# Will this change to a Trainium2 kernel pass its check?

The kernel runs 3 model parts in a row (falcon3, mt5d, qwen306) on the 8 cores of one Trainium2 chip. It is written with Tile and Bass and kept as a source tree under src/, which a build step joins into one file. The check builds it, runs it in the instruction-level simulator with the race detector on, and compares the outputs with a reference. The source before the change passes.

## The change

~~~diff
--- a/src/common/consts.py
+++ b/src/common/consts.py
@@ -30,8 +30,8 @@
         self.rows = take("rows", [R + 2, 256], BF16)
         self.cols = take("cols", [128, 4, R + 2], F32)
         self.table = k.nc.inline_tensor(per_core_table(), "t_core")
-        self.all = (self.gap, self.ident_f, self.ident, self.ones_f, self.ones, self.causal, self.turn, self.pair,
-                    self.key_at, self.eps, self.rows, self.cols)
+        self.first = (self.gap, self.ident_f, self.ident, self.ones_f, self.ones, self.causal, self.pair, self.key_at, self.eps)
+        self.second = (self.gap, self.ident_f, self.ident, self.ones_f, self.causal, self.turn, self.pair, self.rows, self.cols)
         self.at, at = {}, 0
         for name, n in ROWS:
             self.at[name] = (at, at + n)
--- a/src/common/exchange.py
+++ b/src/common/exchange.py
@@ -21,6 +21,14 @@
         self.send(dst, src, block, repeat=pattern)
     def scatter(self, dst, src, pattern, block=False):
         self.send(dst, src, block, rearrange=pattern)
+    def to_pair(self, dst, slot, src):
+        sem = self.free.pop(0)
+        for arm in self.tc.SwitchCoreId([mybir.EngineType.Pool], n=ARMS):
+            rank = arm.logical % 8
+            for target in (rank, rank ^ 1):
+                to = core_of(arm, target)
+                self.cc.remote_dma(slot(rank % 2), src, remote_sem=sem, pid=to.pnc, routing_id=to.rid, dma_engine_mask=route(arm, rank, target))
+            self.cc.wait_inc(sem, sum(route(arm, r, rank).bit_count() for r in (rank, rank ^ 1)), acquire=[dst])
     def to_first(self, dst, slot, src):
         sem = self.free.pop(0)
         for arm in self.tc.SwitchCoreId([mybir.EngineType.Pool], n=ARMS):
--- a/src/common/shards.py
+++ b/src/common/shards.py
@@ -1,10 +1,9 @@
 ALL = ("core_a", "core_b", "hbm")
-KV = ("core_a", "core_b")
 QUARTER = ("core_b", "hbm")
 HALF = ("core_a",)
 def spec():
     falcon3 = {
-        "falcon3_w_q": (None, ALL), "falcon3_w_k": (None, KV), "falcon3_w_v": (None, KV),
+        "falcon3_w_q": (None, ALL), "falcon3_w_k": (None, ALL), "falcon3_w_v": (None, ALL),
         "falcon3_w_o": (None, ALL), "falcon3_g_m": (ALL,),
         "falcon3_w_gate": (None, ALL), "falcon3_w_up": (None, ALL), "falcon3_w_down": (ALL, None),
     }
--- a/src/falcon3/attention.py
+++ b/src/falcon3/attention.py
@@ -34,7 +34,7 @@
     o = k.bank[4 + t]
     for d in range(2):
         for j in range(t + 1):
-            mm = k.pe.matmul(o[:, 128 * d:128 * d + 128], p.v[:, j, d::2], p.pT[t][:, j, :], start=j == 0, stop=j == t)
+            mm = k.pe.matmul(o[:, 128 * d:128 * d + 128], p.v[:, j, 128 * d:128 * d + 128], p.pT[t][:, j, :], start=j == 0, stop=j == t)
     k.A.wait(k.P.up(mm))
     return k.A.up(k.act.copy(p.mix[t][:], o[:, 0:256]))
 def start(k):
@@ -47,7 +47,7 @@
     k.section.finish(mixed(k, 0, p.rows[0]), p.mix[0])
     k.section.uses("P", p.p[0], p.pT[0])
     k.section.finish(p.rows[1], p.p[1])
-    k.section.uses("VA", *k.bank[0:3], k.bank[4], k.bank[6], k.bank[7])
+    k.section.uses("VA", *k.bank[0:3], k.bank[4])
 def second(k):
     p = k.f
     k.section.finish(mixed(k, 1, p.rows[1]), p.mix[1])
--- a/src/falcon3/front.py
+++ b/src/falcon3/front.py
@@ -56,57 +56,69 @@
         for t in range(2):
             last = k.dve.tensor_tensor(out[:, t::2], b[:, 256 * i + 128 * t:256 * i + 128 * t + 128], p.rbc[:, t::2], ALU.mult)
     p.turn_ready = k.V.up(last)
-def project(k, name, bank, h):
+def project_q(k, h):
     p = k.f
-    w = getattr(p, "w" + name)
-    k.P.wait(p.w_in[name][h])
+    k.P.wait(p.w_in["q"][h])
     for j in range(8 * h, 8 * h + 8):
-        k.P.wait(p.xT_in[j // 4])
         for m in range(2):
-            mm = k.pe.matmul(k.bank[bank][:, 256 * m:256 * m + 256], w[:, j, 128 * m:128 * m + 128], p.xT[:, j, :],
+            mm = k.pe.matmul(k.bank[4][:, 256 * m:256 * m + 256], p.wq[:, j, 128 * m:128 * m + 128], p.xT[:, j, :],
                              start=j == 0 and m == 0, stop=j == 15, skip_group_check=True)
     return k.P.up(mm)
-def project_v(k, h):
+def halves(k):
     p = k.f
-    k.P.wait(p.w_in["v"][h])
-    for j in range(8 * h, 8 * h + 8):
+    for j in range(16):
+        k.P.wait(p.w_in["k"][j // 8], p.xT_in[j // 4])
+        mm = k.pe.matmul(k.bank[5][:, 0:256], p.wk[:, j, :], p.xT[:, j, :], start=j == 0, stop=j == 15)
+    k.V.wait(k.P.up(mm))
+    k.section.finish(k.V.up(k.dve.tensor_copy(p.k_half[:], k.bank[5][:, 0:256])), p.k_half, k.bank[5])
+    for j in range(16):
+        k.P.wait(p.w_in["v"][j // 8])
         for t in range(2):
-            mm = k.pe.matmul(k.bank[6][:, 256 * t:256 * t + 256], p.xT[:, j, 128 * t:128 * t + 128], p.wv[:, j, :],
+            mm = k.pe.matmul(k.bank[6][:, 128 * t:128 * t + 128], p.xT[:, j, 128 * t:128 * t + 128], p.wv[:, j, :],
                              start=j == 0 and t == 0, stop=j == 15, skip_group_check=True)
-    return k.P.up(mm)
-def turn(k, bank, out, full):
+    k.A.wait(k.P.up(mm))
+    k.section.finish(k.A.up(k.act.copy(p.v_half[:], k.bank[6][:, 0:256])), p.v_half, k.bank[6])
+def send_halves(k):
     p = k.f
-    b = k.bank[bank][:].rearrange("p (h n) -> p h n", h=2)
+    for name in "kv":
+        dst, src = getattr(p, name + "_pair"), getattr(p, name + "_half")
+        k.x.to_pair(dst[:], lambda i: dst[:, i, :], src[:])
+def turn(k, src, out, full):
+    p = k.f
     k.V.wait(full, p.turn_ready)
-    k.dve.tensor_tensor(p.t1[:], b, p.cos[:].unsqueeze(1).to_broadcast([128, 2, 256]), ALU.mult)
-    both = k.V.up(k.dve.tensor_tensor(p.t2[:], b, p.sin[:].unsqueeze(1).to_broadcast([128, 2, 256]), ALU.mult))
+    k.dve.tensor_tensor(p.t1[:], src, p.cos[:].unsqueeze(1).to_broadcast([128, 2, 256]), ALU.mult)
+    both = k.V.up(k.dve.tensor_tensor(p.t2[:], src, p.sin[:].unsqueeze(1).to_broadcast([128, 2, 256]), ALU.mult))
     k.V.wait(both)
     k.dve.tensor_tensor(out[:, 0, :], p.t1[:, 0, :], p.t2[:, 1, :], ALU.subtract)
     done = k.V.up(k.dve.tensor_tensor(out[:, 1, :], p.t1[:, 1, :], p.t2[:, 0, :], ALU.add))
     k.V.wait(done)
     return done
-def run(k, between):
-    p = k.f
+def first(k):
+    p, s = k.f, k.section
     warm(k, 7, 5)
     transpose_x(k)
     token_factors(k)
-    project(k, "q", 4, 0)
-    project(k, "k", 5, 0)
-    q = project(k, "q", 4, 1)
+    halves(k)
+    s.uses("P", p.x_rows, p.wk, p.wv, p.xT)
+    s.uses("VA", p.x_rows, p.small, p.junk, *k.bank[0:4], k.bank[7])
+def second(k):
+    p, s = k.f, k.section
+    project_q(k, 0)
     turn_tables(k)
-    k.c.turn_cols(k, k.bank[0], p.xT_in[0])
-    kk = project(k, "k", 5, 1)
-    p.q_in = turn(k, 4, p.q, q)
-    p.k_in = turn(k, 5, p.k, kk)
-    project_v(k, 0)
-    between(k)
-    k.A.wait(project_v(k, 1))
+    k.c.turn_cols(k, k.bank[0], None)
+    q = project_q(k, 1)
+    p.q_in = turn(k, k.bank[4][:].rearrange("p (h n) -> p h n", h=2), p.q, q)
+    s.uses("P", p.xT, p.wq, p.diag, p.cos_rows, p.sin_rows)
+    s.uses("VA", p.small, p.rbc, p.t1, p.t2, p.cos, p.sin, p.q, k.bank[2], k.bank[3], k.bank[4], k.bank[7])
+def third(k):
+    p, s = k.f, k.section
+    p.k_in = turn(k, p.k_pair[:], p.k, None)
+    v = p.v_pair[:].rearrange("p d (t n) -> p t d n", t=2)
     for t in range(2):
-        v = k.act.activation(p.v[:, t, :], k.bank[6][:, 256 * t:256 * t + 256], ACT.Copy, scale=p.small[:, t:t + 1])
-    p.v_in = k.A.up(v)
-    s = k.section
-    s.finish(p.k_in, k.bank[5])
-    s.finish(p.v_in, p.v)
-    s.uses("P", p.x_rows, p.xT, p.wq, p.wk, p.wv, p.diag, p.cos_rows, p.sin_rows, p.q, p.k)
-    s.uses("VA", p.x_rows, p.small, p.rbc, p.t1, p.t2, p.cos, p.sin, p.junk)
+        last = k.act.activation(p.v[:, t, :].rearrange("p (d n) -> p d n", d=2), v[:, t], ACT.Copy, scale=p.small[:, t:t + 1])
+    p.v_in = k.A.up(last)
+    s.finish(p.v_in, p.v, p.v_pair)
+    s.uses("V", p.k_pair, p.t1, p.t2, p.cos, p.sin)
+    s.uses("P", p.k, p.q)
+    s.uses("VA", p.small)
 
--- a/src/falcon3/load.py
+++ b/src/falcon3/load.py
@@ -9,12 +9,11 @@
 def qkv(k):
     p = k.f
     p.w_in = {"q": [], "k": [], "v": []}
-    for names in ("qk", "v"):
+    for n in "kvq":
         for h in range(2):
-            for n in names:
-                w = getattr(p, "w" + n)
-                src = k.ins["falcon3_w_" + n].rearrange("(p kt) n -> p kt n", kt=16)
-                p.w_in[n].append(k.w.load(w, w[:, 8 * h:8 * h + 8, :], src[:, 8 * h:8 * h + 8, :]))
+            w = getattr(p, "w" + n)
+            src = k.ins["falcon3_w_" + n].rearrange("(p kt) n -> p kt n", kt=16)
+            p.w_in[n].append(k.w.load(w, w[:, 8 * h:8 * h + 8, :], src[:, 8 * h:8 * h + 8, :]))
 def gain(k):
     p, b = k.f, k.batch[0]
     b.load(p.gain_raw, p.gain_raw[:], k.ins["falcon3_g_a"].rearrange("(p kt) -> p kt", p=128))
@@ -27,8 +26,9 @@
         b.load(dst, dst[:], k.ins[name].rearrange("(p t) d -> p t d", t=2))
 def wo(k):
     w = k.f.wo
+    src = k.ins["falcon3_w_o"].rearrange("(k p) n -> p k n", p=128)
     for h in range(2):
-        k.w.load(w, *paired(k, w[:, 8 * h:8 * h + 8, :], "falcon3_w_o", 4 * h, 4 * h + 4))
+        k.w.load(w, w[:, 8 * h:8 * h + 8, :], src[:, 8 * h:8 * h + 8, :])
 def gate_up(k, group, which="gate up"):
     p = k.f
     for n in which.split():
--- a/src/falcon3/plan.py
+++ b/src/falcon3/plan.py
@@ -8,7 +8,7 @@
         A = a.region("A")
         self.x_rows = A.take("f_x_rows", [128, 2, 2048], BF16, EARLY)
         self.xT = A.take("f_xT", [128, 16, 256], BF16, EARLY)
-        self.wq, self.wk, self.wv = (A.take(f"f_w{n}", [128, 16, 256], BF16, EARLY) for n in "qkv")
+        self.wq, self.wk, self.wv = (A.take(f"f_w{n}", [128, 16, 256 if n == "q" else 128], BF16, EARLY) for n in "qkv")
         self.wo = A.take("f_wo", [128, 16, 256], BF16, (F_FRONT, F_WO2))
         B = a.region("B0"), a.region("B1")
         self.gate, self.up = ([r.take(f"f_{n}{g}", [128, 4, 1024], BF16, (F_FRONT, F_FFN)) for g in range(4)] for r, n in zip(B, ("gate", "up")))
@@ -18,6 +18,11 @@
         self.x1_all = [E.take(f"f_x1_all{t}", [128, 8, 256], BF16, (F_WO, F_FFN2)) for t in range(2)]
         self.x1_own = E.take("f_x1_own", [128, 8, 64], BF16, (F_WO2, M_SELF))
         self.ssq_all = E.take("f_ssq_all", [8, 256], F32, (F_WO, F_FFN))
+        P = a.region("E", 16, 2)
+        self.k_pair = P.take("f_k_pair", [128, 2, 256], BF16, EARLY)
+        self.v_pair = P.take("f_v_pair", [128, 2, 256], BF16, EARLY)
+        P = a.region("S", 17, 1)
+        self.k_half, self.v_half = (P.take(f"f_{n}_half", [128, 256], BF16, EARLY) for n in "kv")
         E = a.region("E", 0)
         self.part_in = [E.take(f"f_part_in{i}", [128, 8, n], BF16, (F_DOWN, M_SELF)) for i, n in enumerate((192, 320))]
         E = a.region("E", 8)
--- a/src/schedule.py
+++ b/src/schedule.py
@@ -25,11 +25,21 @@
         load.wo(k)
         load.gate_up(k, 0)
         k.c.make_rest(k)
-        front.run(k, attention.start)
+        front.first(k)
+        k.section.uses("PVAG", *k.c.first)
+    front.send_halves(k)
+    with Section(k):
+        front.second(k)
+        k.c.make_rest(k)
+        k.section.uses("PVA", *k.c.second)
+    with Section(k):
+        front.third(k)
+        attention.start(k)
         front.own_x(k)
         warm(k, 7, 2)
         attention.first(k)
-        k.section.uses("PVAG", *k.c.all)
+        k.section.uses("P", p.x_rows, k.c.ident)
+        k.section.uses("V", k.c.causal)
     attention.send(k, 0)
     with Section(k):
         attention.second(k)
@@ -173,8 +183,8 @@
     m.norm = Columns(k, 6, 32, 768, m.sq, m.hg, m.r)
     q.norm = Columns(k, 8, 16, 1024, q.sq, q.hg, q.r)
     k.turner = cache.Turner(k)
-    into = (*f.mix_all, *f.x1_all, f.ssq_all, f.x1_own, *f.part_in, m.k_all, *m.v_all, m.ck_all, m.cv_all, m.h_all, m.part_in, m.next_in, q.sum1, q.sum2)
-    k.x = Exchange(k, 22, [t[:] for t in into] + [t[:, :] for t in (k.y0_all, k.y1_all, k.tail_all)])
+    into = (f.k_pair, f.v_pair, *f.mix_all, *f.x1_all, f.ssq_all, f.x1_own, *f.part_in, m.k_all, *m.v_all, m.ck_all, m.cv_all, m.h_all, m.part_in, m.next_in, q.sum1, q.sum2)
+    k.x = Exchange(k, 24, [t[:] for t in into] + [t[:, :] for t in (k.y0_all, k.y1_all, k.tail_all)])
     with tc.manual_schedule():
         falcon3(k)
         mt5d(k)
~~~

## Review

The diff splits front.run into three sections in src/schedule.py, adds a second call of k.c.make_rest(k) and replaces k.c.all by k.c.first and k.c.second. Which constants does src/common/consts.py write, and with which waits?

~~~text
$ cat -n src/common/consts.py | sed -n '1,80p'
1	import numpy as np
2	from src.common.arena import BF16, F32
3	from src.common.kernel import ALU, ds
4	from src.common.stages import END, F_FRONT
5	NEG = -1.0e30
6	LIFE = (F_FRONT, END)
7	EPS = 1.0e-6
8	ROWS = (("falcon3_g_m", 1), ("mt5d_g_a", 3), ("mt5d_g_c", 3), ("mt5d_g_m", 3), ("qwen306_g_a", 4), ("qwen306_g_m", 4))
9	R = 18
10	def per_core_table():
11	    t = np.zeros((8, 128, 2), np.float32)
12	    for c in range(8):
13	        t[c, :, 0] = 24 * c + np.arange(128) % 32
14	        t[c, :, 1] = float(c == 0)
15	    return t
16	class Consts:
17	    def __init__(self, k):
18	        region = k.arena.region("K")
19	        take = lambda name, shape, dtype: region.take("c_" + name, shape, dtype, LIFE)
20	        self.gap = take("gap", [128, 128], F32)
21	        self.ident_f, self.ident = take("ident_f", [128, 128], F32), take("ident", [128, 128], BF16)
22	        self.ones_f, self.ones = take("ones_f", [128, 128], F32), take("ones", [128, 128], BF16)
23	        self.causal = take("causal", [128, 256], F32)
24	        self.turn = take("turn", [128, 128], F32)
25	        self.pair = take("pair", [128, 16], F32)
26	        self.zero = take("zero", [128, 512], BF16)
27	        self.core = take("core", [128, 2], F32)
28	        self.key_at = take("key_at", [128, 192], F32)
29	        self.eps = take("eps", [128, 1], F32)
30	        self.rows = take("rows", [R + 2, 256], BF16)
31	        self.cols = take("cols", [128, 4, R + 2], F32)
32	        self.table = k.nc.inline_tensor(per_core_table(), "t_core")
33	        self.all = (self.gap, self.ident_f, self.ident, self.ones_f, self.ones, self.causal, self.turn, self.pair,
34	                    self.key_at, self.eps, self.rows, self.cols)
35	        self.at, at = {}, 0
36	        for name, n in ROWS:
37	            self.at[name] = (at, at + n)
38	            at += n
39	    def col(self, name):
40	        lo, hi = self.at[name]
41	        return self.cols[:, 0:2, lo:hi].rearrange("p m r -> p r m")
42	    def head(self, i, j):
43	        return self.cols[:, 2 + j, R + i:R + i + 1]
44	    def load(self, k):
45	        b, ins = k.batch[1], k.ins
46	        for name, n in ROWS:
47	            lo, hi = self.at[name]
48	            b.load(self.rows, self.rows[lo:hi, :], ins[name].rearrange("(r n) -> r n", r=n))
49	        for j, (gain, part) in enumerate((("qwen306_g_qn", "qwen306_cos"), ("qwen306_g_kn", "qwen306_sin"))):
50	            b.load(self.rows, self.rows[R:R + 1, 128 * j:128 * j + 128], ins[gain].rearrange("(r n) -> r n", r=1))
51	            for h in (0, 64):
52	                b.load(self.rows, self.rows[R + 1:R + 2, 128 * j + h:128 * j + h + 64], ins[part][:, :])
53	        self.rows_in = b.close()
54	    def load_core(self, k):
55	        b = k.batch[2]
56	        b.load(self.core, self.core[:], self.table[ds(k.pool.partition_id(), 1), :, :].rearrange("c p n -> (c p) n"))
57	        self.core_in = b.close()
58	    def make(self, k):
59	        line, g, v = k.G, k.pool, k.dve
60	        gap = line.up(g.iota(self.gap[:], [[1, 128]], base=0, channel_multiplier=-1, allow_small_or_imprecise_dtypes=True))
61	        k.V.wait(gap)
62	        v.tensor_scalar(self.ident[:], self.gap[:], 0.0, None, ALU.is_equal)
63	        self.ident_in = k.V.up(v.tensor_scalar(self.ident_f[:], self.gap[:], 0.0, None, ALU.is_equal))
64	        self.zero_in = line.up(g.memset(self.zero[:], 0.0))
65	        g.memset(self.ones_f[:], 1.0)
66	        g.memset(self.ones[:], 1.0)
67	        self.ones_in = line.up(g.memset(self.eps[:], EPS))
68	        g.memset(self.causal[:, 0:128], 0.0)
69	        self.iotas = line.up(g.iota(self.key_at[:], [[1, 192]], base=0, channel_multiplier=0, allow_small_or_imprecise_dtypes=True))
70	        for q in range(4):
71	            rows = self.pair[32 * q:32 * q + 32, :]
72	            k.G.wait(self.iotas)
73	            self.iotas = line.up(g.iota(rows, [[-2, 16]], base=8 * q, channel_multiplier=1, allow_small_or_imprecise_dtypes=True))
74	    def turn_cols(self, k, bank, free):
75	        k.P.wait(self.rows_in, self.ident_in, free)
76	        b, n = bank.bitcast(BF16), R + 2
77	        views = (self.rows[:, 0::2], self.rows[:, 1::2], self.rows[:, 0:128], self.rows[:, 128:256])
78	        for i, view in enumerate(views):
79	            full = k.pe.transpose(b[:, n * i:n * i + n], view, self.ident[0:n, 0:n])
80	        k.V.wait(k.P.up(full))
~~~

Lines 1 to 80 show gap, ones, causal, key_at and pair written in make, and turn_cols waiting on the free argument, now None; make_rest lies below line 80 and was not shown. What does make_rest write after being called in both the first and second section, and what does it read?

~~~text
$ cat -n src/common/consts.py | sed -n '80,130p'
80	        k.V.wait(k.P.up(full))
81	        self.cols_in = k.V.up(k.dve.tensor_copy(self.cols[:], b[:, 0:4 * n].rearrange("p (i n) -> p i n", i=4)))
82	        k.section.uses("V", bank)
83	    def make_rest(self, k):
84	        v = k.dve
85	        k.V.wait(self.iotas)
86	        v.tensor_scalar(self.causal[:, 128:256], self.gap[:], 0.0, NEG, ALU.is_gt, ALU.mult)
87	        minus = k.V.up(v.tensor_scalar(self.turn[:], self.gap[:], -64.0, -1.0, ALU.is_equal, ALU.mult))
88	        k.V.wait(minus)
89	        v.scalar_tensor_tensor(self.turn[:], self.gap[:], 64.0, self.turn[:], ALU.is_equal, ALU.add)
90	        square = k.V.up(v.tensor_scalar(self.pair[:], self.pair[:], -0.5, None, ALU.add))
91	        k.V.wait(square)
92	        square = k.V.up(v.tensor_tensor(self.pair[:], self.pair[:], self.pair[:], ALU.mult))
93	        k.V.wait(square)
94	        self.rest_in = k.V.up(v.tensor_scalar(self.pair[:], self.pair[:], 0.3, NEG, ALU.is_gt, ALU.mult))
~~~

The diff rewrites the opening sections of src/schedule.py around front.first, front.second, front.third and k.c.make_rest, whose body starts after line 80 of src/common/consts.py. Which calls stand in those sections before the change, and what runs ahead of and after them?

~~~text
$ cat -n src/schedule.py | sed -n '1,66p'
1	from src.common.consts import Consts
2	from src.common.exchange import Exchange
3	from src.common.kernel import Kernel
4	from src.common.lines import Section
5	from src.common.norms import Columns
6	from src.common.warm import warm
7	from src.falcon3 import attention, down, ffn, front, load, plan, reduce, wo
8	from src.mt5d import attention as m_attention, cross, ffn as m_ffn, load as m_load, memory, out, plan as m_plan, qkv, reduce as m_reduce
9	from src.qwen306 import attention as q_attention, cache, ffn as q_ffn, load as q_load, plan as q_plan, qkv as q_qkv
10	LN_EXP, SILU, GELU = "natural_log_exp_and_others", "silu_and_others", "gelu_apprx_tanh_and_others"
11	def tables(k, name):
12	    k.act.preload_act_table_set(name)
13	def falcon3(k):
14	    p = k.f
15	    with Section(k):
16	        tables(k, LN_EXP)
17	        k.rank = k.pe.partition_id()
18	        load.x(k)
19	        k.c.make(k)
20	        load.gain(k)
21	        load.turn_rows(k)
22	        k.c.load(k)
23	        k.c.load_core(k)
24	        load.qkv(k)
25	        load.wo(k)
26	        load.gate_up(k, 0)
27	        k.c.make_rest(k)
28	        front.run(k, attention.start)
29	        front.own_x(k)
30	        warm(k, 7, 2)
31	        attention.first(k)
32	        k.section.uses("PVAG", *k.c.all)
33	    attention.send(k, 0)
34	    with Section(k):
35	        attention.second(k)
36	    attention.send(k, 1)
37	    with Section(k):
38	        warm(k, 4, 14)
39	    for t in range(2):
40	        with Section(k):
41	            if t == 0:
42	                k.w.hold_sent(p.mix[1])
43	                load.gate_up(k, 1, "gate")
44	            wo.run(k, t)
45	        wo.send(k, t)
46	    with Section(k):
47	        wo.squares(k)
48	        wo.residual(k)
49	        k.w.hold(warm(k, 4, 23))
50	        load.gate_up(k, 1, "up")
51	    wo.send_squares(k)
52	    wo.send_residual(k)
53	    with Section(k):
54	        ffn.start(k, 0)
55	    with Section(k):
56	        ffn.start(k, 1)
57	        k.w.depth = 6
58	        for group in (2, 3):
59	            load.gate_up(k, group)
60	        load.down(k)
61	        m_load.first(k, "kvq")
62	        m_load.memory(k)
63	        m_load.second(k)
64	        ffn.finish(k, lambda: tables(k, SILU))
65	        down.first(k)
66	        down.product(k, (4, 5))
~~~

Lines 90 to 94 of consts.py transform pair in place, so a second pass squares minus 1e30 into an F32 overflow; schedule.py keeps line 27 and the diff adds another make_rest. Does the library's simulator or verdict treat an intermediate infinity as an error, and in which files is that said?

~~~text
$ grep -rnE 'isfinite|isinf|isnan|[Nn]on-?finite|nan_check|check_nan|require_finite|NaN' lib/concourse
(library or docs, not printed)
~~~

The grep pointed to lib/concourse/bass_interp.py line 5033 and bass2jax.py line 3060, where a finite-value check is on by default in simulation. Does bass_interp.py show what it tests, outputs or inputs?

~~~text
$ grep -rnE 'require_finite|isfinite|isinf|nonfinite|non-finite' lib/concourse/bass_interp.py
(library or docs, not printed)
~~~

In bass_interp.py the flag is handed on at line 5137 and not tested there, so what it tests was not shown. Which library stub or page describes require_finite?

~~~text
$ grep -rnE 'require_finite: bool|[Nn]onfinite|[Nn]on-finite|is not finite|must be finite|finite (value|output|check)|(produces?|produced|writes?|wrote|read|holds?) (an? )?(inf|NaN|nan)|overflows' lib
(library or docs, not printed)
~~~

The stub bass_interp_rust.pyi describes NonfiniteError at line 169 and default-on require_finite flags at 976 and 986. Section comes from src/common/lines.py by schedule.py line 4. How do its finish, uses and waits treat a tick such as self.iotas, or None, after the section that raised it ended?

~~~text
$ cat -n src/common/lines.py | sed -n '1,80p'
1	class Counter:
2	    def __init__(self, k, name):
3	        self.sem, self.n, self.base = k.tc.alloc_semaphore(name), 0, 0
4	        k.counters.append(self)
5	    def up(self, ins, by=1):
6	        ins.then_inc(self.sem, by)
7	        self.n += by
8	        return self, self.n
9	class Line(Counter):
10	    def __init__(self, k, eng, name):
11	        super().__init__(k, name)
12	        self.eng, self.seen, self.name = eng, {}, name
13	    def wait(self, *marks):
14	        for m in marks:
15	            if m is None:
16	                continue
17	            who, n = m
18	            if n > who.base and n > self.seen.get(who, 0):
19	                self.eng.wait_ge(who.sem, n - who.base)
20	                self.seen[who] = n
21	class Section:
22	    def __init__(self, k):
23	        self.k, self.done, self.rest = k, {}, {}
24	    def __enter__(self):
25	        for c in self.k.counters:
26	            c.base = c.n
27	        self.body = self.k.tc.tile_critical(done=self.done)
28	        self.body.__enter__()
29	        self.k.section = self
30	        return self
31	    def finish(self, mark, *tensors):
32	        who, n = mark
33	        self.done.setdefault((who.sem, n - who.base), []).extend(t[:] for t in tensors)
34	    def uses(self, engines, *tensors):
35	        for t in tensors:
36	            self.rest.setdefault(id(t), (t, set()))[1].update(engines)
37	    def __exit__(self, *exc):
38	        if exc[0] is None:
39	            for c in self.k.counters:
40	                if c.n > c.base:
41	                    self.finish((c, c.n))
42	            for t, engines in self.rest.values():
43	                lines = [getattr(self.k, e) for e in engines]
44	                lines = [c for c in lines if c.n > c.base]
45	                assert lines, f"no engine of {engines} has a mark here: {t.name}"
46	                for c in lines:
47	                    self.finish((c, c.n), t)
48	        self.k.section = None
49	        return self.body.__exit__(*exc)
~~~

Section.finish and uses register tensors with a mark, and wait skips marks at or below base, so iotas and rows_in of the first section put no wait in the second; the section boundary must order them. What do the doc pages state about tile_critical and its done argument?

~~~text
$ grep -rnE 'tile_critical|done=|[Ff]inite|NaN|[Ii]nfinit|overflow' docs
(library or docs, not printed)
~~~

The grep pointed to docs/trainium-docs/programming-models/02-tile.md lines 118 to 160 for sections with done, including left-out tensors, which concerns turn: first's make_rest writes it while the tuple first omits it. What orders a later section's access to a tensor listed or left out, and does a left-out one merely delay?

~~~text
$ cat -n docs/trainium-docs/programming-models/02-tile.md | sed -n '116,166p'
(library or docs, not printed)
~~~

The page's line 160 shows that leaving turn out of first's done list costs drains and later accesses wait for all earlier work, so it stays ordered. Where do tiles share regions E and S with k_pair and k_half, and does src/ switch require_finite off?

~~~text
$ grep -rnE 'require_finite|rest_in|c\.turn\b|c\.pair|c\.zero|zero_in|c\.core\b|region\("[ES]|EARLY|F_FRONT|def region|self\.regions|"S"|"E"|"K"' src
src/qwen306/plan.py:22:        E = a.region("E", 0, 8)
src/qwen306/plan.py:46:        S = a.region("S", 8, 5)
src/qwen306/attention.py:15:    s2 = k.V.up(k.dve.tensor_tensor(p.s2[:], n[:, 0:16], c.pair[:], ALU.add))
src/qwen306/attention.py:17:    k.section.uses("V", p.s2, c.pair, n)
src/qwen306/qkv.py:46:    half = k.P.up(k.pe.matmul(r[:, 0:48], c.turn[:], p.u[:], start=True, stop=True))
src/qwen306/qkv.py:68:    k.section.uses("P", p.usq, p.v, p.qpad, p.qrow, c.turn, c.ones_f)
src/common/stages.py:1:F_FRONT, F_ATT, F_WO, F_WO2, F_FFN, F_FFN2, F_DOWN, F_DOWN2 = range(8)
src/common/warm.py:2:    k.P.wait(k.c.zero_in)
src/common/warm.py:4:        mm = k.pe.matmul(k.bank[bank][:], k.c.zero[:, 0:128], k.c.zero[:], start=True, stop=True)
src/common/warm.py:5:    k.section.uses("P", k.c.zero, k.bank[bank])
src/common/arena.py:3:REGIONS = {"K": 7, "A": 48, "B0": 32, "B1": 32, "C": 32, "D": 15, "E": 18, "S": 21, "X": 2.5}
src/common/arena.py:26:    def region(self, name, at=0.0, size=None):
src/common/consts.py:4:from src.common.stages import END, F_FRONT
src/common/consts.py:6:LIFE = (F_FRONT, END)
src/common/consts.py:18:        region = k.arena.region("K")
src/common/consts.py:64:        self.zero_in = line.up(g.memset(self.zero[:], 0.0))
src/common/consts.py:94:        self.rest_in = k.V.up(v.tensor_scalar(self.pair[:], self.pair[:], 0.3, NEG, ALU.is_gt, ALU.mult))
src/mt5d/plan.py:32:        S = a.region("S", 4, 4)
src/mt5d/plan.py:43:        S = a.region("S", 13, 8)
src/mt5d/plan.py:49:        S = a.region("S", 13, 8)
src/mt5d/plan.py:52:        E = a.region("E", 8, 8)
src/mt5d/ffn.py:31:        nxt = k.V.up(k.dve.scalar_tensor_tensor(p.next[:, 2 * u:2 * u + 2, :], x, k.c.core[:, 1:2], wide, ALU.mult, ALU.add))
src/mt5d/ffn.py:39:    k.section.uses("VA", *p.g, p.x, k.c.core, *k.bank[0:7])
src/mt5d/qkv.py:12:    k.dve.tensor_scalar(k.m.mask[:], c.key_at[:], c.core[:, 0:1], -1.0e30, ALU.is_gt, ALU.mult)
src/mt5d/qkv.py:13:    k.section.uses("V", k.m.mask, c.key_at, c.core)
src/falcon3/plan.py:2:from src.common.stages import F_ATT, F_DOWN, F_DOWN2, F_FFN, F_FFN2, F_FRONT, F_WO, F_WO2, M_QKV, M_SELF
src/falcon3/plan.py:3:EARLY = (F_FRONT, F_FRONT)
src/falcon3/plan.py:9:        self.x_rows = A.take("f_x_rows", [128, 2, 2048], BF16, EARLY)
src/falcon3/plan.py:10:        self.xT = A.take("f_xT", [128, 16, 256], BF16, EARLY)
src/falcon3/plan.py:11:        self.wq, self.wk, self.wv = (A.take(f"f_w{n}", [128, 16, 256], BF16, EARLY) for n in "qkv")
src/falcon3/plan.py:12:        self.wo = A.take("f_wo", [128, 16, 256], BF16, (F_FRONT, F_WO2))
src/falcon3/plan.py:14:        self.gate, self.up = ([r.take(f"f_{n}{g}", [128, 4, 1024], BF16, (F_FRONT, F_FFN)) for g in range(4)] for r, n in zip(B, ("gate", "up")))
src/falcon3/plan.py:15:        self.down = a.region("C").take("f_down", [128, 8, 2048], BF16, (F_FRONT, M_QKV))
src/falcon3/plan.py:16:        E = a.region("E")
src/falcon3/plan.py:21:        E = a.region("E", 0)
src/falcon3/plan.py:23:        E = a.region("E", 8)
src/falcon3/plan.py:25:        self.junk = a.region("E", 8).take("f_junk", [128, 2048], BF16, EARLY)
src/falcon3/plan.py:26:        S = a.region("S", 0, 8)
src/falcon3/plan.py:27:        self.q, self.k, self.v = (S.take(f"f_{n}", [128, 2, 256], BF16, (F_FRONT, F_ATT)) for n in "qkv")
src/falcon3/plan.py:29:        self.x_ownT = S.take("f_x_ownT", [128, 2, 256], BF16, (F_FRONT, F_WO2))
(54 lines in all)
~~~

The listing printed junk at E from 8, but stopped at 40 of 54 lines, so a switch for require_finite and the rest of S were not shown. Which tiles of src/falcon3/plan.py lie at S 17 to 18, or E 16 to 18, during F_FRONT?

~~~text
$ cat -n src/falcon3/plan.py | sed -n '1,60p'
1	from src.common.arena import BF16, F32
2	from src.common.stages import F_ATT, F_DOWN, F_DOWN2, F_FFN, F_FFN2, F_FRONT, F_WO, F_WO2, M_QKV, M_SELF
3	EARLY = (F_FRONT, F_FRONT)
4	class Plan:
5	    def __init__(self, a):
6	        self.tile_in = {}
7	        self.ffn_in = {}
8	        A = a.region("A")
9	        self.x_rows = A.take("f_x_rows", [128, 2, 2048], BF16, EARLY)
10	        self.xT = A.take("f_xT", [128, 16, 256], BF16, EARLY)
11	        self.wq, self.wk, self.wv = (A.take(f"f_w{n}", [128, 16, 256], BF16, EARLY) for n in "qkv")
12	        self.wo = A.take("f_wo", [128, 16, 256], BF16, (F_FRONT, F_WO2))
13	        B = a.region("B0"), a.region("B1")
14	        self.gate, self.up = ([r.take(f"f_{n}{g}", [128, 4, 1024], BF16, (F_FRONT, F_FFN)) for g in range(4)] for r, n in zip(B, ("gate", "up")))
15	        self.down = a.region("C").take("f_down", [128, 8, 2048], BF16, (F_FRONT, M_QKV))
16	        E = a.region("E")
17	        self.mix_all = [E.take(f"f_mix_all{t}", [128, 8, 256], BF16, (F_ATT, F_WO2)) for t in range(2)]
18	        self.x1_all = [E.take(f"f_x1_all{t}", [128, 8, 256], BF16, (F_WO, F_FFN2)) for t in range(2)]
19	        self.x1_own = E.take("f_x1_own", [128, 8, 64], BF16, (F_WO2, M_SELF))
20	        self.ssq_all = E.take("f_ssq_all", [8, 256], F32, (F_WO, F_FFN))
21	        E = a.region("E", 0)
22	        self.part_in = [E.take(f"f_part_in{i}", [128, 8, n], BF16, (F_DOWN, M_SELF)) for i, n in enumerate((192, 320))]
23	        E = a.region("E", 8)
24	        self.part = [E.take(f"f_part{i}", [128, 8, n], BF16, (F_DOWN, M_SELF)) for i, n in enumerate((192, 320))]
25	        self.junk = a.region("E", 8).take("f_junk", [128, 2048], BF16, EARLY)
26	        S = a.region("S", 0, 8)
27	        self.q, self.k, self.v = (S.take(f"f_{n}", [128, 2, 256], BF16, (F_FRONT, F_ATT)) for n in "qkv")
28	        self.mix = [S.take(f"f_mix{t}", [128, 256], BF16, (F_ATT, F_WO2)) for t in range(2)]
29	        self.x_ownT = S.take("f_x_ownT", [128, 2, 256], BF16, (F_FRONT, F_WO2))
30	        self.rbc = S.take("f_rbc", [128, 256], F32, (F_FRONT, F_FFN2))
31	        self.small = S.take("f_small", [128, 16], F32, (F_FRONT, F_FFN))
32	        F = a.region("S", 8, 9)
33	        self.t1, self.t2 = (F.take(f"f_t{i}", [128, 2, 256], F32, EARLY) for i in (1, 2))
34	        self.cos, self.sin = (F.take(f"f_{n}", [128, 256], F32, EARLY) for n in ("cos", "sin"))
35	        self.cos_rows, self.sin_rows = (F.take(f"f_{n}_rows", [128, 2, 128], BF16, EARLY) for n in ("cos", "sin"))
36	        self.diag = F.take("f_diag", [128, 2, 128], F32, EARLY)
37	        self.gain, self.gain_raw = F.take("f_gain", [128, 16], F32, EARLY), F.take("f_gain_raw", [128, 16], BF16, EARLY)
38	        W = a.region("S", 8, 8)
39	        self.x1f = [W.take(f"f_x1f{t}", [128, 2, 128], F32, (F_WO, F_FFN)) for t in range(2)]
40	        self.x1g = [W.take(f"f_x1g{t}", [128, 256], BF16, (F_WO, F_FFN)) for t in range(2)]
41	        self.sq = [W.take(f"f_sq{t}", [128, 256], BF16, (F_WO, F_WO2)) for t in range(2)]
42	        self.x1b = W.take("f_x1b", [128, 8, 64], BF16, (F_WO, F_FFN))
43	        self.ssq = W.take("f_ssq", [1, 256], F32, (F_WO, F_FFN))
44	        self.diag2 = W.take("f_diag2", [128, 2, 128], F32, (F_WO, F_FFN))
45	        T = a.region("S", 17, 4)
46	        self.s = [T.take(f"f_s{t}", [128, 256], F32, (F_ATT, F_ATT)) for t in range(2)]
47	        self.p = [T.take(f"f_p{t}", [128, 256], BF16, (F_ATT, F_ATT)) for t in range(2)]
48	        self.pT = [T.take(f"f_pT{t}", [128, 2, 128], BF16, (F_ATT, F_ATT)) for t in range(2)]
49	        self.hid = a.region("S", 0).take("f_hid", [128, 8, 256], BF16, (F_FFN, M_QKV))
50	        self.act = [a.region("S", 4 + 3 * t).take(f"f_act{t}", [128, 256], F32, (F_FFN, F_FFN2)) for t in range(2)]
51	        self.glu = [a.region("S", 16 + 2 * t).take(f"f_glu{t}", [128, 2, 256], F32, (F_FFN, F_FFN2)) for t in range(2)]
52	        Y = a.region("S", 8, 5)
53	        self.y0T = Y.take("f_y0T", [128, 16, 32], BF16, (F_DOWN, M_SELF))
54	        self.y0r = Y.take("f_y0r", [32, 2048], BF16, (F_DOWN, M_SELF))
~~~

plan.py lines 32 to 37 end the F placements by S 17, line 45 puts s, p and pT there only from F_ATT, and junk takes 4 KB from E 8, so k_half and k_pair share no F_FRONT bytes. Does src/ switch off the finite check, who calls make_rest, and how do remote_dma and wait_inc track a send?

~~~text
$ grep -rnE '[Ff]inite|nan\b|make_rest|c\.all\b|remote_dma|wait_inc|hold_sent|def core_of|def route|bass_jit|sim_' src
src/schedule.py:27:        k.c.make_rest(k)
src/schedule.py:32:        k.section.uses("PVAG", *k.c.all)
src/schedule.py:42:                k.w.hold_sent(p.mix[1])
src/schedule.py:136:        k.w.hold_sent(k.m.next)
src/common/stream.py:19:    def hold_sent(self, tensor):
src/common/consts.py:83:    def make_rest(self, k):
src/common/exchange.py:4:def core_of(arm, rank):
src/common/exchange.py:8:def route(arm, source, target):
src/common/exchange.py:18:        inc = self.cc.remote_dma_broadcast_einops(dst, src, remote_sem=sem, **pattern)
src/common/exchange.py:19:        self.cc.wait_inc(sem, inc, acquire=[dst], block_collective=block)
src/common/exchange.py:28:            self.cc.remote_dma(slot(rank), src, remote_sem=sem, pid=target.pnc, routing_id=target.rid,
src/common/exchange.py:31:                self.cc.wait_inc(sem, sum(route(arm, r, 0).bit_count() for r in range(8)), acquire=[dst])
~~~

No line of src/ switches the finite check off; schedule.py line 27 is the one call of make_rest before the change, the diff adds a second; remote_dma names a remote semaphore and wait_inc acquires the destination, while source release was not shown. Does the changed kernel stop on the infinity in pair?

## Verdict

1. The change splits the front into three sections around an exchange of K and V halves. schedule.py line 27 keeps make_rest, and the diff adds another in the second section.
2. Before, make_rest ran once. consts.py lines 70 to 73 write pair once in make, and lines 90 to 94 turn it in place into 0 or -1e30.
3. The second pass starts from that mask. Line 90 gives about -1e30; line 92 squares it to 1e60, above the F32 maximum of about 3.4e38, so pair holds infinity. Line 94 would restore -1e30, but the infinity was written and read first. causal and turn come out the same.
4. Order: iotas puts no wait in the second section (lines.py line 18), but Tile orders the body's accesses to listed tiles; turn, which the first section's body writes and the tuple first leaves out, costs drains, and accesses to it are held back behind all work before them (02-tile.md line 160). This is no race on these lines.
5. Memory: k_half and k_pair share no bytes with F_FRONT tiles (plan.py lines 25 and 32 to 46).
6. Open: release of k_half at S 17 before s[0] is written there, the arrival counts of to_pair, the weight queue, and the new V and w_o layouts. These were not read through and weigh less.
7. The finite check is on by default (bass_interp.py line 5033), and src/ does not switch it off. That it tests this output is likely, not seen. The infinity likely stops the run.

Forecast: NaN or inf.

## The check

~~~text
tile_stack_falcon3_mt5d_qwen306.py: 41 modules, 1788 lines
E   concourse.bass_interp.WorkerFailure: Worker process crashed during simulation: 1 (exit code 1), 2 (exit code 1), 3 (exit code 1), 4 (exit code 1), 5 (exit code 1), 6 (exit code 1), 7 (exit code 1), 8 (exit code 1)
E   Worker 1 raised bass_rust.NonfiniteError: timed_kernel/c_pair_101 has 1968 nonfinite elements, 96.09375%
E   caused by RuntimeError: in instruction I-1363: OpDebugInfo(OpDebugInfoData { op_name: None, tensorizer_id: None, filename: Some("tile_stack_falcon3_mt5d_qwen306.py"), lineno: Some(254), bass_funcname: Some("common_consts__Consts.make_rest"), kernel_name: Some("test_tile_stack_falcon3_mt5d_qwen306:timed_kernel"), 
E   (The other workers' errors are in this exception's `raised`, and on stderr.)
1 failed
~~~

## Finding the cause

The run stopped as weighed: NonfiniteError names c_pair with 1968 nonfinite elements in Consts.make_rest. The diff leaves the call of schedule.py line 27 in the first section and adds one in the second. In the changed file, which of the two calls stands in the section whose uses list names turn?

~~~text
$ cat -n src/schedule.py | sed -n '13,46p'
13	def falcon3(k):
14	    p = k.f
15	    with Section(k):
16	        tables(k, LN_EXP)
17	        k.rank = k.pe.partition_id()
18	        load.x(k)
19	        k.c.make(k)
20	        load.gain(k)
21	        load.turn_rows(k)
22	        k.c.load(k)
23	        k.c.load_core(k)
24	        load.qkv(k)
25	        load.wo(k)
26	        load.gate_up(k, 0)
27	        k.c.make_rest(k)
28	        front.first(k)
29	        k.section.uses("PVAG", *k.c.first)
30	    front.send_halves(k)
31	    with Section(k):
32	        front.second(k)
33	        k.c.make_rest(k)
34	        k.section.uses("PVA", *k.c.second)
35	    with Section(k):
36	        front.third(k)
37	        attention.start(k)
38	        front.own_x(k)
39	        warm(k, 7, 2)
40	        attention.first(k)
41	        k.section.uses("P", p.x_rows, k.c.ident)
42	        k.section.uses("V", k.c.causal)
43	    attention.send(k, 0)
44	    with Section(k):
45	        attention.second(k)
46	    attention.send(k, 1)
~~~

Line 33 stands in the section whose list second names turn, after front.second; line 27 stands in the first, whose list omits turn. Removing line 27 also removes the vector engine's wait for iotas there. Do the steps of front.first read ones, eps or gap under waits of their own?

~~~text
$ cat -n src/falcon3/front.py | sed -n '1,66p'
1	from src.common import norms
2	from src.common.arena import BF16
3	from src.common.kernel import ACT, ALU, ds
4	from src.common.warm import warm
5	from src.falcon3.config import DIM
6	def transpose_x(k):
7	    p, c = k.f, k.c
8	    p.xT_in, free = [], {}
9	    for i in range(8):
10	        t, q = i // 4, i % 4
11	        b = k.bank[q].bitcast(BF16)
12	        k.P.wait(p.x_in[t], c.ident_in, free.get(q))
13	        for m in range(4):
14	            full = k.pe.transpose(b[:, 128 * m:128 * m + 128], p.x_rows[:, t, 4 * q + m::16], c.ident[:])
15	        full = k.P.up(full)
16	        out = p.xT[:, 4 * q:4 * q + 4, 128 * t:128 * t + 128]
17	        if i % 2 == 0:
18	            k.V.wait(full, p.gain_in)
19	            gain = p.gain[:, 4 * q:4 * q + 4].unsqueeze(2).to_broadcast([128, 4, 128])
20	            free[q] = k.V.up(k.dve.tensor_tensor(out, b[:, 0:512].rearrange("p (m n) -> p m n", m=4), gain, ALU.mult))
21	        else:
22	            k.A.wait(full, p.gain_in)
23	            for m in range(4):
24	                last = k.act.activation(out[:, m, :], b[:, 128 * m:128 * m + 128], ACT.Copy, scale=p.gain[:, 4 * q + m:4 * q + m + 1])
25	            free[q] = k.A.up(last)
26	        if t:
27	            p.xT_in.append(free[q])
28	def own_x(k):
29	    p = k.f
30	    b = k.bank[3].bitcast(BF16)
31	    for m in range(2):
32	        for t in range(2):
33	            full = k.pe.transpose(b[:, 256 * m + 128 * t:256 * m + 128 * t + 128], p.x_rows[:, t, ds(k.rank * 256 + m, 128, 2)], k.c.ident[:])
34	    k.A.wait(k.P.up(full))
35	    p.own_done = k.A.up(k.act.copy(p.x_ownT[:], b[:, 0:512].rearrange("p (m n) -> p m n", m=2)))
36	    k.section.finish(p.own_done, p.x_ownT, k.bank[3])
37	def token_factors(k):
38	    p, ssq = k.f, None
39	    k.A.wait(k.c.ones_in)
40	    for t in range(2):
41	        k.A.wait(p.x_in[t], ssq)
42	        ssq = k.A.up(k.act.activation(p.junk[:], p.x_rows[:, t, :], ACT.Square, accum_out=p.small[:, t:t + 1]))
43	    p.factors_in = norms.rsqrt(k, p.small[:, 0:2], p.small[:, 0:2], DIM, ssq)
44	def turn_tables(k):
45	    p, c = k.f, k.c
46	    k.P.wait(c.ones_in, p.xT_in[2])
47	    for t, bank in enumerate((7, 2)):
48	        rows = norms.across(k, p.rbc[:, 128 * t:128 * t + 128], p.small[:, t:t + 1], p.diag, k.bank[bank], t, p.factors_in)
49	    b = k.bank[3].bitcast(BF16)
50	    k.P.wait(c.rows_in, p.xT_in[3])
51	    for i, src in enumerate((p.cos_rows, p.sin_rows)):
52	        for t in range(2):
53	            full = k.pe.transpose(b[:, 256 * i + 128 * t:256 * i + 128 * t + 128], src[:, t, :], c.ident[:])
54	    k.V.wait(k.P.up(full), rows)
55	    for i, out in enumerate((p.cos, p.sin)):
56	        for t in range(2):
57	            last = k.dve.tensor_tensor(out[:, t::2], b[:, 256 * i + 128 * t:256 * i + 128 * t + 128], p.rbc[:, t::2], ALU.mult)
58	    p.turn_ready = k.V.up(last)
59	def project_q(k, h):
60	    p = k.f
61	    k.P.wait(p.w_in["q"][h])
62	    for j in range(8 * h, 8 * h + 8):
63	        for m in range(2):
64	            mm = k.pe.matmul(k.bank[4][:, 256 * m:256 * m + 256], p.wq[:, j, 128 * m:128 * m + 128], p.xT[:, j, :],
65	                             start=j == 0 and m == 0, stop=j == 15, skip_group_check=True)
66	    return k.P.up(mm)
~~~

Yes for what front.first reads: token_factors waits for ones_in at line 39, transpose_x for ident_in at line 12 and gain_in at lines 18 and 22, none of them resting on iotas; gap is not named there. Does the kernel pass with the call in the first section taken out?

NonfiniteError names c_pair inside Consts.make_rest. make_rest turns pair in place (consts.py lines 90 to 94). The change added the call at schedule.py line 33 but left the old one at line 27. The first pass leaves 0 or -1e30 in pair. In the second, line 90 leaves -1e30 practically unchanged and line 92 squares it to 1e60, above the F32 maximum of about 3.4e38. The count agrees: pair has 128 x 16 = 2048 elements, and 1968 of 2048 is the printed 96.09375%, likely the masked ones. The call to remove is that of line 27: the tuple second lists turn, which make_rest writes, and first does not.

~~~diff
--- a/src/schedule.py
+++ b/src/schedule.py
@@ -24,7 +24,6 @@
         load.qkv(k)
         load.wo(k)
         load.gate_up(k, 0)
-        k.c.make_rest(k)
         front.first(k)
         k.section.uses("PVAG", *k.c.first)
     front.send_halves(k)
~~~

The kernel likely passes: pair is transformed once, in the second section, after the section boundary has ordered it behind the iota writes of make. The exchange and the new V and w_o layouts were not read through, so a wrong value or a race behind the infinity stays possible.

~~~text
tile_stack_falcon3_mt5d_qwen306.py: 41 modules, 1787 lines
Relative error of output 0 in the simulator: 4.798e-03
Relative error of output 1 in the simulator: 7.653e-03
Relative error of output 2 in the simulator: 7.531e-03
1 passed
~~~

## Why

In src/common/consts.py, make_rest rewrites the tile pair in place: line 90 subtracts 0.5, line 92 squares, and line 94 leaves 0 or -1e30. The change kept the call in the first section of src/schedule.py (line 27) and added one in the second (line 33). The second pass therefore started from the finished mask, and squaring -1e30 gives 1e60, beyond the F32 range. The run stopped with NonfiniteError on c_pair in Consts.make_rest, 1968 elements being nonfinite. Removing line 27 alone, with the call in the second section kept, gave a pass, which bears out the doubled call as the cause. In these runs the in-place rewrite of pair held where make_rest was called once, before the change in the first section and after the fix in the second, and failed where it was called twice.

Read before the verdict: src/common/consts.py:1-80, src/common/consts.py:80-130, src/schedule.py:1-66, src/common/lines.py:1-80, docs/trainium-docs/programming-models/02-tile.md:116-166, src/falcon3/plan.py:1-60.
